# Will this change to a Trainium2 kernel pass its check?

The kernel runs 3 model parts in a row (persimmon, moonl, qwen317) on the 8 cores of one Trainium2 chip. It is written with Tile and Bass and kept as a source tree under src/, which a build step joins into one file. The check builds it, runs it in the instruction-level simulator with the race detector on, and compares the outputs with a reference. The source before the change passes.

## The change

~~~diff
--- a/src/common/exchange.py
+++ b/src/common/exchange.py
@@ -38,7 +38,7 @@
         for lo, hi, tile in chunks:
             last = ex.gather(tile[:], own[:, lo * n : hi * n])
     return chunks, last
-def to_rank0(ctx, stream, pieces, whole, behind=None, then=lambda: None):
+def to_rank0(ctx, stream, pieces, whole, behind=None, own=lambda: None, then=lambda: None):
     tc = ctx.tc
     with tc.collective(replica_groups=GROUP, shared_outs=[whole], sems=1, stream=stream) as cc:
         (got,) = cc.sems
@@ -52,22 +52,23 @@
             else:
                 total = sum(bin(get_cc_xor_peer_info(arm.logical + r, r).peer_dma_mask).count("1") for r in range(1, CORES))
                 cc.wait_entry_barrier(synchronizes=[whole])
-                for slot, mine in pieces:
-                    sent.append(ctx.nc.gpsimd.dma_start(out=slot(0), in_=mine))
+                own()
                 cc.wait_inc(got, total * len(pieces), acquire=[whole])
                 then()
             for send in sent if behind is not None else ():
                 order.after(ctx, send, behind, "others have the DMA engines")
 def publish(ctx, name, n, y, blocks, behind=None):
-    count = sum(hi - lo for lo, hi in blocks)
-    whole, at, pieces, stores = ctx.nc.dram_tensor(f"whole_{name}", [count, CORES, OWN, y.shape[-1]], BF), 0, [], []
+    count, half = sum(hi - lo for lo, hi in blocks), y.shape[-1] // 2
+    whole, at, pieces, own, stores = ctx.nc.dram_tensor(f"whole_{name}", [count, CORES, OWN, y.shape[-1]], BF), 0, [], [], []
     for lo, hi in blocks:
-        part = whole[at : at + hi - lo]
-        one = hi - lo == 1
-        pieces.append((lambda rank, part=part, one=one: part[0, rank] if one else part[:, rank], y[OWN * lo : OWN * hi, :]))
-        out, rows, half = ctx.outs[n][128 * lo : 128 * hi, :], part.rearrange("i r j f -> (i r j) f"), y.shape[-1] // 2
-        stores += [(out[:, a : a + half], rows[:, a : a + half]) for a in (0, half)]
+        part, mine = whole[at : at + hi - lo], y[OWN * lo : OWN * hi, :]
+        one, out = hi - lo == 1, ctx.outs[n][128 * lo : 128 * hi, :].rearrange("(i r j) f -> i r j f", r=CORES, j=OWN)
+        pieces.append((lambda rank, part=part, one=one: part[0, rank] if one else part[:, rank], mine))
+        own.append((out[0, 0] if one else out[:, 0], mine))
+        for cols in (slice(0, half), slice(half, 2 * half)):
+            stores.append(tuple(t[:, 1:, :, cols].rearrange("i r j f -> i (r j) f") for t in (out, part)))
         at += hi - lo
     flat = whole[:, :, :, :].rearrange("i r j f -> (i r j) f")
-    to_rank0(ctx, f"publish_{name}", pieces, flat, behind, lambda: [ctx.nc.sync.dma_start(out=out, in_=in_) for out, in_ in stores])
+    copy = lambda pairs: [ctx.nc.sync.dma_start(out=out, in_=in_) for out, in_ in pairs]
+    to_rank0(ctx, f"publish_{name}", pieces, flat, behind, lambda: copy(own), lambda: copy(stores))
 
--- a/src/common/places.py
+++ b/src/common/places.py
@@ -49,7 +49,7 @@
     "k_past": (4, A + 10, W + 106.5, W + 84, W + 110.5), "v_past": (16, W),
     "q_kT": (8, W + 16, A + 24), "q_w_qkv": (16, W + 60), "q_w_o": (8, W + 76),
     "q_x_own": (0.75, A + 9.25), "q_mine": (1 / 32, A + 9), "q_xT_own": (0.375, W + 119), "q_xT": _const(4000, 3072), "q_yT": (0.375, W + 119.5),
-    "q_sqT": (3, W + 121), "q_h": (3, W + 31), "q_part": (1, W + 35), "q_arrived": (8, W + 36), "q_y2": (1, W + 44), "q_one": (0.125, W + 45),
+    "q_sqT": (3, W + 121), "q_h": (4, W + 31), "q_part": (1, W + 35), "q_arrived": (8, W + 36), "q_y2": (1, W + 44), "q_one": (0.125, W + 45),
     "q_qk": (1, W + 45.125), "q_u": (1, W + 46.125), "q_t": (1, W + 28), "q_sq2": (1, W + 29), "q_qkv": (0.75, W + 30),
     "q_qm": (1, A + 10), "q_p": (1, A + 11), "q_pT": (1, A + 12), "q_dot": (0.5, A + 13), "q_fresh": (0.0625, A + 13.5),
     "q_mix": (0.1875, A + 13.625),
--- a/src/qwen317/heads.py
+++ b/src/qwen317/heads.py
@@ -2,11 +2,10 @@
 from src.common.arena import Banks
 from src.common.types import ACT, ALU, BF, F32
 from src.qwen317 import config as c
-from src.qwen317.take import BLOCKS
 def project(ctx, plan):
     ps = Banks(ctx, "q_qkv", [4]).next([c.ROWS, 4, c.HEAD], F32)
     for k in range(c.KT):
-        ctx.nc.tensor.matmul(ps[:], plan.h[:, k % BLOCKS, :], plan.w_qkv[:, k, :], start=k == 0, stop=k == c.KT - 1)
+        ctx.nc.tensor.matmul(ps[:], plan.h[:, k, :], plan.w_qkv[:, k, :], start=k == 0, stop=k == c.KT - 1)
     return ps
 def norm_and_turn(ctx, plan, ps):
     nc, one = ctx.nc, plan.one
--- a/src/qwen317/loads.py
+++ b/src/qwen317/loads.py
@@ -70,7 +70,4 @@
             lo, other = 64 * half, 64 - 64 * half
             nc.vector.scalar_tensor_tensor(plan.table[:, n, 1, lo : lo + 64], raw[:, 1, lo : lo + 64], factor * (2 * half - 1),
                                            raw[:, 2 + n, other : other + 64], ALU.mult, ALU.mult)
-def gain(ctx, plan):
-    for k in range(c.KT):
-        ctx.nc.vector.tensor_scalar_mul(plan.w_qkv[:, k, :], plan.w_qkv[:, k, :], ctx.const.col("qwen317_g_a", k))
 
--- a/src/qwen317/out.py
+++ b/src/qwen317/out.py
@@ -6,6 +6,9 @@
 HALF = 256
 def _quarters():
     return [(a, half, slice(16 - 16 * half, 48 - 16 * half)) for half in range(2) for a in range(4)]
+def prepare(ctx, plan):
+    plan.parts = ctx.tile("q_arrived", [P, CORES, HALF], BF)
+    ctx.nc.vector.memset(plan.parts[:], 0.0)
 def begin(ctx, plan, y1):
     plan.part_ps = Banks(ctx, "q_o", [3]).next([P, HALF], F32)
     for a, half, window in _quarters():
@@ -19,18 +22,17 @@
             lo, at = 512 * a + HALF * half, window.start + 32 * d
             nc.tensor.matmul(ps[32 * a : 32 * a + 32, :], plan.mix[:, at : at + 32], plan.w_o[:, d, lo : lo + HALF],
                              start=False, stop=d == 1 and half == 1)
-    part = ctx.tile("q_part", [P, HALF], BF)
-    nc.scalar.copy(part[:], ps[:])
-    plan.parts = ctx.tile("q_arrived", [P, CORES, HALF], BF)
-    exchange.gather(ctx, "out", plan.parts[:], part[:])
+    plan.part = ctx.tile("q_part", [P, HALF], BF)
+    nc.scalar.copy(plan.part[:], ps[:])
+    exchange.to_rank0(ctx, "out", [(lambda rank: plan.parts[:, rank, :], plan.part[:])], plan.parts[:])
 def store(ctx, plan):
     nc = ctx.nc
     y = Banks(ctx, "q_y2", [0]).next([P, HALF], F32)
     for r in range(CORES):
-        nc.tensor.matmul(y[:], ctx.const.ident[:], plan.parts[:, r, :], start=r == 0, stop=r == CORES - 1)
+        nc.tensor.matmul(y[:], ctx.const.ident[:], plan.parts[:, r, :] if r else plan.part[:], start=r == 0, stop=r == CORES - 1)
     y2 = ctx.tile("q_y2", [P, HALF], BF)
     nc.vector.tensor_copy(y2[:], y[:])
-    for n, (a, half, _) in enumerate(_quarters()):
-        lo, row = 512 * a + HALF * half, 32 * a + 16 * half
-        (nc.sync, nc.scalar)[n % 2].dma_start(out=ctx.outs[2][:, lo : lo + HALF], in_=y2[row : row + 16, :])
+    out = ctx.outs[2].rearrange("b (a h c) -> a h b c", a=4, h=2)
+    for lo, queue in ((0, nc.sync), (2, nc.scalar)):
+        queue.dma_start(out=out[lo : lo + 2], in_=y2[32 * lo : 32 * lo + 64, :])
 
--- a/src/qwen317/take.py
+++ b/src/qwen317/take.py
@@ -22,19 +22,19 @@
     nc.vector.scalar_tensor_tensor(own[:], ps[:], 0.5, plan.residual[:], ALU.mult, ALU.add)
     plan.arrived = exchange.gather(ctx, "take", plan.xT[:], own[:].rearrange("p k b -> p (k b)"))
 def total(ctx, plan):
-    nc, n, half = ctx.nc, BLOCKS * c.BATCH, BLOCKS // 2
+    nc, n = ctx.nc, BLOCKS * c.BATCH
     ps = Banks(ctx, "q_x", [4]).next([P, n], F32)
     for r in range(CORES):
         nc.tensor.matmul(ps[:], ctx.const.ident[:], plan.xT[:, r, :], start=r == 0, stop=r == CORES - 1)
     y = ctx.tile("q_yT", [P, n], BF)
-    plan.h, plan.squares = (ctx.tile(name, [P, BLOCKS, c.ROWS], BF) for name in ("q_h", "q_sqT"))
+    plan.h, plan.squares = ctx.tile("q_h", [P, c.KT, c.ROWS], BF), ctx.tile("q_sqT", [P, BLOCKS, c.ROWS], BF)
     nc.vector.tensor_copy(y[:], ps[:])
-    by_block = y[:].rearrange("p (k b) -> p k b", b=c.BATCH).unsqueeze(2)
-    spread = lambda tile, lo, hi: (tile[:, lo:hi, :].rearrange("p k (r b) -> p k r b", b=c.BATCH),
-                                   by_block[:, lo:hi].broadcast_to([P, hi - lo, c.ROWS // c.BATCH, c.BATCH]))
-    for lo in (0, half):
-        nc.vector.tensor_copy(*spread(plan.h, lo, lo + half))
-    nc.scalar.activation(*spread(plan.squares, 0, BLOCKS), ACT.Square)
+    by_block, times = y[:].rearrange("p (k b) -> p k b", b=c.BATCH), c.ROWS // c.BATCH
+    for k in range(c.KT):
+        nc.vector.tensor_scalar_mul(plan.h[:, k, :].rearrange("p (r b) -> p r b", b=c.BATCH),
+                                    by_block[:, k % BLOCKS, :].unsqueeze(1).broadcast_to([P, times, c.BATCH]), ctx.const.col("qwen317_g_a", k))
+    nc.scalar.activation(plan.squares[:].rearrange("p k (r b) -> p k r b", b=c.BATCH),
+                         by_block.unsqueeze(2).broadcast_to([P, BLOCKS, times, c.BATCH]), ACT.Square)
 def norm(ctx, plan):
     nc, sums = ctx.nc, Banks(ctx, "q_ss", [5]).next([c.ROWS, 1], F32)
     one = plan.one = ctx.tile("q_one", [c.ROWS, 32], F32)
--- a/src/schedule.py
+++ b/src/schedule.py
@@ -94,7 +94,7 @@
     m_down.begin(ctx, before)
     with ctx.tc.manual_schedule(engines=ENGINES):
         take.part(ctx, plan, before.hid, before.w_down)
-        q_loads.gain(ctx, plan)
+        out.prepare(ctx, plan)
         m_down.tile(ctx, before, 4)
         m_down.tile(ctx, before, 0)
         take.total(ctx, plan)
~~~

## Review

The diff enlarges q_h at W + 31 from 3 to 4 units, next to q_part at W + 35, and moves the allocation of q_arrived at W + 36 earlier. What is the unit, which tiles does the table in src/common/places.py place over those offsets, and what are A and W?

~~~text
$ cat -n src/common/places.py | sed -n '1,80p'
1	SBUF_KB = 207.5
2	W, A = 16.5, 145.0
3	def _const(byte, size):
4	    return (size / 1024, byte / 1024)
5	CONST = {
6	    "ident": _const(0, 256), "mask": _const(256, 256), "ones": _const(512, 256), "pick": _const(768, 32),
7	    "first_rows": _const(8096, 4096),
8	    "vec": _const(800, 480), "eps": (32 / 1024, 1280 / 1024, 1312 / 1024), "own16": _const(1344, 32), "own": _const(1376, 192),
9	    "source": _const(9248, 96), "vec_rows": _const(1632, 256), "vec_raw": _const(1888, 256), "pick_i": _const(2848, 1152),
10	    "stats": (160 / 1024, *((2144 + 160 * i) / 1024 for i in range(4))),
11	    "rows": _const(4000, 4096),
12	    "x_own": _const(8096, 4096),
13	    "q_raw": _const(8096, 1024), "own_row": _const(9120, 64), "head": _const(9184, 32), "head_block": _const(9216, 32),
14	    "table": _const(12192, 3072), "swing": _const(15264, 1536),
15	    "m_turn_k": _const(12192, 512), "m_turn_q": _const(12704, 512), "m_cs": _const(13216, 256),
16	    "q_table": _const(13472, 2048), "of_batch": _const(15520, 1024),
17	}
18	PERSIMMON = {
19	    "w_qk_in": (4, *(W + 24 + 4 * n for n in range(4))), "w_v_in": (4, W + 40, W + 44), "w_qkv": (24, W),
20	    "w_o": (16, *(W + 24 + 16 * a for a in range(4))),
21	    "w_up": (16, *(W + 88.5 + 16 * m for m in range(2))),
22	    "w_down": (8, W, W + 8, W + 16, W + 120.5),
23	    "h": (24, A), "b_qkv": (1.5, A + 59.5), "bias": (1.5, W + 124.5), "moments": (1 / 32, 1568 / 1024, 1600 / 1024, 2784 / 1024, 2816 / 1024), "b_col": (1, A + 57),
24	    "x_half": (2, W + 88.5, W + 90.5), "x": (4, *(W + 92.5 + 4 * i for i in range(5))), "n1": (4, *(W + 112.5 + 4 * i for i in range(3))),
25	    "qT": (6, A + 24), "kT": (3, A + 30), "v": (3, A + 33), "sq": (2, A + 36), "qn": (2, A + 38, A + 40), "turned": (1, A + 42, A + 43),
26	    "tmp": (2, A + 44), "p": (1.5, A + 47, A + 48.5, A + 50), "pT": (1.5, A + 51.5, A + 53, A + 54.5),
27	    "one": (1 / 32, *(A + 56 + i / 32 for i in range(15))), "mix_out": (3, A + 56.5), "mix_in": (3, A + 59.5),
28	    "cs": (0.375, A + 46), "gain_swap": (0.125, A + 46.375), "gains": (0.25, A + 46.5), "gain_row": (0.25, A + 46.75),
29	    "shift": (1 / 32, A + 56.5 - 1 / 32), "minus_mean": (1 / 32, A + 46.75), "unit": (0.1875, A + 46.5), "shift_row": (0.75, W + 126.5),
30	    "sq2": (3, A + 51), "x1_hi": (3, A + 56.5), "x1_lo": (3, A + 32), "mean2": (0.375, A + 45), "root2": (0.375, A + 45.375),
31	    "x1": (8, A + 24), "h2": (3, A + 36), "h2_all": (9, A, A + 3, A + 9, A + 15),
32	    "hid": (12, A + 39), "relu": (1.5, A + 51, A + 52.5, A + 54), "y0": (4, A + 51),
33	    "part": (6, A + 56, A + 32), "arrived": (6, *(A + 6 * a for a in range(4))),
34	}
35	MOONL = {
36	    "m_w_q": (54, W + 24), "m_w_kv": (10.5, W + 78),
37	    "m_w_lift": (18, W + 88.5), "m_w_kT": (9, W + 106.5),
38	    "m_w_o": (12, W, W + 12, A + 39),
39	    "m_w_gu": (24, W + 24), "m_w_down": (12, W + 48),
40	    "m_n1": (3, W + 115.5), "m_h": (2, W + 118.5), "m_lat_own": (1, W + 120.5), "m_lat": (5, A), "m_latT": (5, A + 5),
41	    "m_qT": (2, A + 10), "m_rot": (1.5, A + 12), "m_t1": (3, A + 13.5), "m_t2": (3, W + 121.5), "m_rotT": (1, W + 124.5),
42	    "m_qL": (5.75, A + 32), "m_p": (1.25, A + 56, A + 57.25, A + 58.5), "m_pT": (2, A + 18, A + 20), "m_mixL": (5.75, A + 24),
43	    "m_mixT": (2, A + 30), "m_one": (1 / 32, *(A + 55 + i / 32 for i in range(16))), "m_sq": (1, A + 38),
44	    "m_x3": (6, A + 32), "m_h3": (2, A), "m_sqT": (2, A + 2), "m_x3_hi": (2, A + 4), "m_x3_lo": (2, A + 6), "m_root": (0.5, A + 8), "m_h3_all": (7.5, W + 88.5, W + 91, W + 96),
45	    "m_hid": (5, A + 44), "m_th": (1.25, A + 10, A + 11.25), "m_gate": (1.25, A + 12.5, A + 13.75),
46	    "m_part": (3, W + 103.5, W + 88.5, A + 55, A + 58, W + 91.5), "m_arrived": (3, A, A + 3, A + 6, A + 16, A + 19), "m_y1": (3, W + 116),
47	}
48	QWEN = {
49	    "k_past": (4, A + 10, W + 106.5, W + 84, W + 110.5), "v_past": (16, W),
50	    "q_kT": (8, W + 16, A + 24), "q_w_qkv": (16, W + 60), "q_w_o": (8, W + 76),
51	    "q_x_own": (0.75, A + 9.25), "q_mine": (1 / 32, A + 9), "q_xT_own": (0.375, W + 119), "q_xT": _const(4000, 3072), "q_yT": (0.375, W + 119.5),
52	    "q_sqT": (3, W + 121), "q_h": (3, W + 31), "q_part": (1, W + 35), "q_arrived": (8, W + 36), "q_y2": (1, W + 44), "q_one": (0.125, W + 45),
53	    "q_qk": (1, W + 45.125), "q_u": (1, W + 46.125), "q_t": (1, W + 28), "q_sq2": (1, W + 29), "q_qkv": (0.75, W + 30),
54	    "q_qm": (1, A + 10), "q_p": (1, A + 11), "q_pT": (1, A + 12), "q_dot": (0.5, A + 13), "q_fresh": (0.0625, A + 13.5),
55	    "q_mix": (0.1875, A + 13.625),
56	}
57	PLACES = CONST | PERSIMMON | MOONL | QWEN
~~~

The table gives W = 16.5 and A = 145.0, likely in KB. q_h now ends at W + 35, exactly where q_part begins. The place of q_arrived is W + 36 to W + 44, inside that of m_w_gu, W + 24 to W + 48, and q_arrived is now taken and cleared before take.total. Hazards so far: q_arrived over a live m_w_gu, and the engine order. What does src/schedule.py put before and after out.prepare?

~~~text
$ cat -n src/schedule.py | sed -n '50,129p'
50	    return finish, later
51	def load_ahead(ctx, before, plan, a):
52	    if a:
53	        ctx.stream.hold(before.sent[a])
54	        m_loads.o(ctx, plan, a - 1)
55	    if a == 1:
56	        m_loads.turn_lift(ctx, plan)
57	def moonl_begins(ctx, before, plan, a):
58	    plan.y0 = before.y
59	    if a < latent.CHUNKS:
60	        latent.squares(ctx, plan, a)
61	    if a == latent.CHUNKS - 1:
62	        latent.norm(ctx, plan)
63	def moonl(ctx, plan, after, finish_before):
64	    latent.turn_own(ctx, plan)
65	    latent.project(ctx, plan)
66	    with ctx.tc.manual_schedule(engines={mybir.EngineType.PE}):
67	        query.run(ctx, plan, lambda: latent.turn_all(ctx, plan))
68	        finish_before()
69	    ctx.stream.hold(plan.lat_arrived)
70	    keys = [q_loads.keys(ctx, quarter) for quarter in range(4)]
71	    m_loads.gate_up(ctx, plan)
72	    m_loads.down(ctx, plan)
73	    q_loads.weights(ctx, after, "q")
74	    m_attention.run(ctx, plan)
75	    m_attention.lift(ctx, plan)
76	    ctx.stage()
77	    m_oproj.run(ctx, plan)
78	    ctx.stage()
79	    ring = Banks(ctx, "kT", [2, 3])
80	    for quarter in range(4):
81	        q_loads.turn_keys(ctx, after, quarter, keys[quarter], ring)
82	    ctx.stage()
83	    take.prepare(ctx, after, plan.x3_hi, plan.x3_lo)
84	    ctx.stage()
85	    ctx.stream.hold(plan.hg_arrived)
86	    exchange.publish(ctx, "0", 0, plan.y0, [(0, p.TILES)], plan.hg_arrived)
87	    q_loads.weights(ctx, after, "kv")
88	    q_loads.values(ctx, after)
89	    q_loads.output(ctx, after)
90	    m_up.run(ctx, plan)
91	    ctx.stage()
92	def moonl_ends_and_qwen(ctx, before, plan):
93	    ctx.const.log_and_exp(ctx)
94	    m_down.begin(ctx, before)
95	    with ctx.tc.manual_schedule(engines=ENGINES):
96	        take.part(ctx, plan, before.hid, before.w_down)
97	        q_loads.gain(ctx, plan)
98	        m_down.tile(ctx, before, 4)
99	        m_down.tile(ctx, before, 0)
100	        take.total(ctx, plan)
101	        ps = q_heads.project(ctx, plan)
102	        take.norm(ctx, plan)
103	        q_heads.norm_and_turn(ctx, plan, ps)
104	        m_down.send(ctx, before, "m_down", (4, 0), ctx.trigger)
105	        m_down.tile(ctx, before, 1)
106	        m_down.send(ctx, before, "m_down_2", (1,))
107	        q_attention.queries(ctx, plan)
108	        last = m_down.collect(ctx, before, (4,))
109	        s = q_attention.scores(ctx, plan)
110	        q_attention.softmax(ctx, plan, s)
111	        last()
112	        m_down.tile(ctx, before, 2, ("act",))
113	        m_down.tile(ctx, before, 3, ("act",))
114	        m_down.send(ctx, before, "m_down_3", (2, 3))
115	        m_down.collect(ctx, before, (0, 1))()
116	        exchange.publish(ctx, "1_a", 1, before.y, [(0, 2), (4, 5)])
117	        out.begin(ctx, plan, before.y)
118	        q_attention.mix(ctx, plan)
119	        out.send(ctx, plan)
120	        m_down.collect(ctx, before, (2, 3))()
121	        exchange.publish(ctx, "1_b", 1, before.y, [(2, 4)])
122	        warm.pe(ctx, 8, before.w_down[:, 0, :512], 2)
123	        out.store(ctx, plan)
124	def run(ctx):
125	    first, second = Persimmon(), Moonl()
126	    finish, third = persimmon(ctx, first, second)
127	    moonl(ctx, second, third, finish)
128	    moonl_ends_and_qwen(ctx, second, third)
~~~

The table showed the overlap of q_arrived with m_w_gu but not the transport. The diff sends the Qwen output through exchange.to_rank0 in place of exchange.gather. In src/common/exchange.py, which barrier, count and order does to_rank0 have?

~~~text
$ cat -n src/common/exchange.py | sed -n '1,74p'
1	from concourse import mybir
2	from concourse.replica_groups import get_cc_xor_peer_info
3	from src.common import order
4	from src.common.types import BF, CORES, GROUP, OWN, P
5	class Exchange:
6	    def __init__(self, ctx, outs, stream):
7	        self.ctx = ctx
8	        self.block = ctx.tc.collective(replica_groups=GROUP, shared_outs=outs, sems=len(outs), stream=stream)
9	    def __enter__(self):
10	        self.handle, self.sent = self.block.__enter__(), 0
11	        return self
12	    def __exit__(self, *error):
13	        return self.block.__exit__(*error)
14	    def _send(self, out, in_, **pattern):
15	        cc, sem = self.handle, self.handle.sems[self.sent]
16	        self.sent += 1
17	        inc = cc.remote_dma_broadcast_einops(out, in_, remote_sem=sem, **pattern)
18	        self.trigger = cc.last_trigger
19	        return cc.wait_inc(sem, inc, acquire=[out])
20	    def gather(self, out, in_, pattern="R p f -> S p R f", **sizes):
21	        return self._send(out, in_, repeat=pattern, sizes=sizes or None)
22	    def scatter(self, out, in_, pattern="R p S f -> S p R f", **sizes):
23	        return self._send(out, in_, rearrange=pattern, sizes=sizes or None)
24	def gather(ctx, stream, out, in_, pattern="R p f -> S p R f", **sizes):
25	    with Exchange(ctx, [out], stream) as ex:
26	        wait = ex.gather(out, in_, pattern, **sizes)
27	    ctx.trigger = ex.trigger
28	    return wait
29	def scatter(ctx, stream, out, in_, pattern="R p S f -> S p R f", **sizes):
30	    with Exchange(ctx, [out], stream) as ex:
31	        wait = ex.scatter(out, in_, pattern, **sizes)
32	    ctx.trigger = ex.trigger
33	    return wait
34	def gather_chunks(ctx, stream, place, own, n, counts):
35	    cuts = [sum(counts[:k]) for k in range(len(counts) + 1)]
36	    chunks = [(lo, hi, ctx.tile(place, [P, CORES, (hi - lo) * n], BF)) for lo, hi in zip(cuts, cuts[1:])]
37	    with Exchange(ctx, [tile[:] for _, _, tile in chunks], stream) as ex:
38	        for lo, hi, tile in chunks:
39	            last = ex.gather(tile[:], own[:, lo * n : hi * n])
40	    return chunks, last
41	def to_rank0(ctx, stream, pieces, whole, behind=None, then=lambda: None):
42	    tc = ctx.tc
43	    with tc.collective(replica_groups=GROUP, shared_outs=[whole], sems=1, stream=stream) as cc:
44	        (got,) = cc.sems
45	        for arm in tc.SwitchCoreId([mybir.EngineType.Pool, mybir.EngineType.SP], n=128):
46	            rank, sent = arm.logical % CORES, []
47	            if rank:
48	                peer = get_cc_xor_peer_info(arm.logical, rank)
49	                for slot, mine in pieces:
50	                    sent.append(cc.remote_dma(slot(rank), mine, remote_sem=got, pid=peer.peer_pid, routing_id=peer.peer_routing_id,
51	                                              dma_engine_mask=peer.peer_dma_mask))
52	            else:
53	                total = sum(bin(get_cc_xor_peer_info(arm.logical + r, r).peer_dma_mask).count("1") for r in range(1, CORES))
54	                cc.wait_entry_barrier(synchronizes=[whole])
55	                for slot, mine in pieces:
56	                    sent.append(ctx.nc.gpsimd.dma_start(out=slot(0), in_=mine))
57	                cc.wait_inc(got, total * len(pieces), acquire=[whole])
58	                then()
59	            for send in sent if behind is not None else ():
60	                order.after(ctx, send, behind, "others have the DMA engines")
61	def publish(ctx, name, n, y, blocks, behind=None):
62	    count = sum(hi - lo for lo, hi in blocks)
63	    whole, at, pieces, stores = ctx.nc.dram_tensor(f"whole_{name}", [count, CORES, OWN, y.shape[-1]], BF), 0, [], []
64	    for lo, hi in blocks:
65	        part = whole[at : at + hi - lo]
66	        one = hi - lo == 1
67	        pieces.append((lambda rank, part=part, one=one: part[0, rank] if one else part[:, rank], y[OWN * lo : OWN * hi, :]))
68	        out, rows, half = ctx.outs[n][128 * lo : 128 * hi, :], part.rearrange("i r j f -> (i r j) f"), y.shape[-1] // 2
69	        stores += [(out[:, a : a + half], rows[:, a : a + half]) for a in (0, half)]
70	        at += hi - lo
71	    flat = whole[:, :, :, :].rearrange("i r j f -> (i r j) f")
72	    to_rank0(ctx, f"publish_{name}", pieces, flat, behind, lambda: [ctx.nc.sync.dma_start(out=out, in_=in_) for out, in_ in stores])
~~~

In src/common/exchange.py the rank 0 arm calls wait_entry_barrier at line 54, while the other arms go straight to remote_dma at lines 50-51. src/schedule.py places m_up.run at line 90, before the take.part and gain lines 96-97. Which library lines define the entry barrier, its release, and the waits of remote_dma?

~~~text
$ grep -rnE 'entry_barrier|synchronizes|def remote_dma|def wait_inc|def SwitchCoreId|shared_outs' lib/concourse
(library or docs, not printed)
~~~

The schedule showed q_loads.gain at src/schedule.py line 97, which the change removes. Which lines across src/ use q_arrived, m_w_gu, q_h, plan.parts, plan.h, gain or qwen317_g_a, and is the gain used elsewhere?

~~~text
$ grep -rnE 'q_arrived|m_w_gu|"q_h"|plan\.parts|plan\.h\b|gain\(|qwen317_g_a|plan\.w_gu|to_rank0|vec_rows|def tile' src
src/main.py:8:def tile_stack_persimmon_moonl_qwen317_kernel(tc, ins, outs):
src/qwen317/loads.py:73:def gain(ctx, plan):
src/qwen317/loads.py:75:        ctx.nc.vector.tensor_scalar_mul(plan.w_qkv[:, k, :], plan.w_qkv[:, k, :], ctx.const.col("qwen317_g_a", k))
src/qwen317/take.py:30:    plan.h, plan.squares = (ctx.tile(name, [P, BLOCKS, c.ROWS], BF) for name in ("q_h", "q_sqT"))
src/qwen317/take.py:36:        nc.vector.tensor_copy(*spread(plan.h, lo, lo + half))
src/qwen317/heads.py:9:        ctx.nc.tensor.matmul(ps[:], plan.h[:, k % BLOCKS, :], plan.w_qkv[:, k, :], start=k == 0, stop=k == c.KT - 1)
src/qwen317/out.py:24:    plan.parts = ctx.tile("q_arrived", [P, CORES, HALF], BF)
src/qwen317/out.py:25:    exchange.gather(ctx, "out", plan.parts[:], part[:])
src/qwen317/out.py:30:        nc.tensor.matmul(y[:], ctx.const.ident[:], plan.parts[:, r, :], start=r == 0, stop=r == CORES - 1)
src/moonl/latent.py:21:    plan.h = ctx.tile("m_h", [P, c.KT, n], BF)
src/moonl/latent.py:22:    turn.with_gain(ctx, Banks(ctx, "m_turn", [6, 7]), plan.n1, lambda k: plan.h[:, k, :], "moonl_g_a")
src/moonl/latent.py:27:        nc.tensor.matmul(ps[:], plan.h[:, k, :], plan.w_kv[:, k, :], start=k == 0, stop=k == c.KT - 1)
src/moonl/down.py:9:    plan.y, plan.parts = ctx.tile("m_y1", [c.MY_TOKENS, c.WIDTH], BF), {}
src/moonl/down.py:11:def tile(ctx, plan, i, engines=("act", "dve")):
src/moonl/down.py:25:    plan.parts[i] = part
src/moonl/down.py:29:            ex.scatter(plan.arrived[i][:], plan.parts[i][:], "R (S j) f -> S (R j) f", j=OWN)
src/moonl/query.py:12:                nc.tensor.matmul(ps[:, h, :], plan.w_q[:, k, lo + h, : c.NOPE], plan.h[:, k, :], start=k == 0, stop=k == c.KT - 1)
src/moonl/query.py:20:            nc.tensor.matmul(ps[:], plan.h[:, k, :], plan.w_q[:, k, lo:hi, c.NOPE :], start=k == 0, stop=k == c.KT - 1)
src/moonl/up.py:25:                        last = nc.tensor.matmul(y[:], plan.w_gu[:, part, k, 128 * m : 128 * m + 128], h4[:, 4 * half : 4 * half + 4, k - lo, :],
src/moonl/up.py:30:        s.finish([plan.w_gu, *(h for _, _, h in plan.hg)], "full")
src/moonl/loads.py:20:    plan.w_gu = ctx.tile("m_w_gu", [P, 2, c.KT, c.MY_HIDDEN], BF)
src/moonl/loads.py:21:    ctx.stream.load(plan.w_gu, *((plan.w_gu[:, n], ctx.ins[f"moonl_w_{name}"].rearrange("(k p) c -> p k c", p=P))
src/moonl/oproj.py:38:                    nc.scalar.mul(own[:, STEP * b + a, :], y[:, a, :], gain(STEP * b + a))
src/moonl/oproj.py:45:            nc.vector.scalar_tensor_tensor(own[:, c.KT - STEP + a, :], y[:, a, :], gain(c.KT - STEP + a), root[:], ALU.mult, ALU.mult)
src/schedule.py:97:        q_loads.gain(ctx, plan)
src/common/turn.py:10:def with_gain(ctx, ring, rows, put, gain, bias=None, step=4):
src/common/ctx.py:10:    def tile(self, name, shape, dtype):
src/common/arena.py:14:    def tile(self, name, shape, dtype):
src/common/consts.py:6:BLOCKS = [("persimmon_g_m", 16), ("persimmon_b_m", 16), ("persimmon_b_up", 8), ("moonl_g_c", 3), ("moonl_g_m", 12), ("qwen317_g_a", 16)]
src/common/consts.py:54:        self.rows, n = ctx.tile("vec_rows", [sum(n for _, n in BLOCKS), P], BF), 0
src/common/places.py:9:    "source": _const(9248, 96), "vec_rows": _const(1632, 256), "vec_raw": _const(1888, 256), "pick_i": _const(2848, 1152),
src/common/places.py:39:    "m_w_gu": (24, W + 24), "m_w_down": (12, W + 48),
src/common/places.py:52:    "q_sqT": (3, W + 121), "q_h": (3, W + 31), "q_part": (1, W + 35), "q_arrived": (8, W + 36), "q_y2": (1, W + 44), "q_one": (0.125, W + 45),
src/common/exchange.py:41:def to_rank0(ctx, stream, pieces, whole, behind=None, then=lambda: None):
src/common/exchange.py:72:    to_rank0(ctx, f"publish_{name}", pieces, flat, behind, lambda: [ctx.nc.sync.dma_start(out=out, in_=in_) for out, in_ in stores])
src/persimmon/attention.py:32:    plan.h = ctx.tile("h", [P, c.KT, c.TOKENS], BF)
src/persimmon/qkv.py:32:            self.ctx.nc.tensor.matmul((self.qk, self.v)[part][:], self.plan.h[:, k, tokens], self.plan.w_qkv[:, lo:hi, k, :],
src/persimmon/ln1.py:31:    evac.copy(ctx, plan.h[:, 8 * half : 8 * half + 8, 128 * i : 128 * i + 128], ps[:], on=on)
~~~

In these lines src/qwen317/heads.py line 9 multiplies plan.h with Qwen's plan.w_qkv, and q_h has one place in the table. Which instructions does the collective block emit at entry, on every core, before an arm sends, and what release of shared_outs do peers wait for?

~~~text
$ cat -n lib/concourse/tile.py | sed -n '690,769p'
(library or docs, not printed)
~~~

Does remote_dma in the collective block wait for the entry barrier by itself, as the arms of to_rank0 with rank above 0 do not call wait_entry_barrier?

~~~text
$ cat -n lib/concourse/tile.py | sed -n '860,939p'
(library or docs, not printed)
~~~

The grep showed plan.w_gu released by s.finish at src/moonl/up.py line 30, after the matmul at line 25. Which engine order does finish name, and what ends the life of m_w_gu, whose bytes q_arrived and q_h take?

~~~text
$ cat -n src/moonl/up.py | sed -n '1,60p'
1	from src.common.arena import Banks
2	from src.common.pipeline import Pipeline
3	from src.common.types import ACT, ALU, BF, CORES, F32, OWN, P
4	from src.moonl import config as c
5	RING, SLOTS = 6, 2
6	def run(ctx, plan):
7	    nc, n = ctx.nc, c.MY_TOKENS
8	    plan.hid = ctx.tile("m_hid", [P, c.HT, c.TILES, CORES, OWN], BF)
9	    ring = Banks(ctx, "m_gu", range(2, 2 + RING))
10	    banks = [ring.next([P, 4, n], F32) for _ in range(RING)]
11	    ths, gates = ([ctx.tile(name, [P, 4, n], F32) for _ in range(SLOTS)] for name in ("m_th", "m_gate"))
12	    pairs = [(m, half) for m in range(c.HT) for half in range(2)]
13	    with Pipeline(ctx, "m_up", ("full", "act", "mid", "dve")).section() as s:
14	        for group in (pairs[: RING // 2], *([pair] for pair in pairs[RING // 2 :])):
15	            ys = {}
16	            for m, half in group:
17	                at = pairs.index((m, half))
18	                s.wait("tensor", "dve", at - RING // 2 + 1)
19	                for part in range(2):
20	                    ys[m, half, part] = banks[(2 * at + part) % RING]
21	            for lo, hi, h in plan.hg:
22	                h4 = h[:].rearrange("p r (k t) -> p r k t", t=n)
23	                for (m, half, part), y in ys.items():
24	                    for k in range(lo, hi):
25	                        last = nc.tensor.matmul(y[:], plan.w_gu[:, part, k, 128 * m : 128 * m + 128], h4[:, 4 * half : 4 * half + 4, k - lo, :],
26	                                                start=k == 0, stop=k == c.KT - 1)
27	                    if hi == c.KT:
28	                        full = s.add("full", last)
29	                        _finish(ctx, plan, s, m, half, part, y, full, ths, gates)
30	        s.finish([plan.w_gu, *(h for _, _, h in plan.hg)], "full")
31	        s.finish([plan.hid, *banks, *ths, *gates], "dve")
32	def _finish(ctx, plan, s, m, half, part, y, full, ths, gates):
33	    nc, pair = ctx.nc, s.count["dve"]
34	    th, gate = ths[pair % SLOTS], gates[pair % SLOTS]
35	    if part == 0:
36	        s.wait("act", "full", full)
37	        s.wait("act", "dve", pair - SLOTS + 1)
38	        s.wait("dve", "act", s.add("act", nc.scalar.activation(th[:], y[:], ACT.Tanh, scale=0.5)))
39	        s.add("mid", nc.vector.scalar_tensor_tensor(gate[:], th[:], 1.0, y[:], ALU.add, ALU.mult))
40	        return
41	    out = plan.hid[:, m, :, 4 * half : 4 * half + 4, :].rearrange("p i r j -> p r i j")
42	    g4, u4 = (t.rearrange("p r (i j) -> p r i j", j=OWN) for t in (gate[:], y[:]))
43	    s.wait("dve", "full", full)
44	    s.wait("dve", "mid", s.count["mid"])
45	    for a in range(4):
46	        last = nc.vector.tensor_tensor(out[:, a], g4[:, a], u4[:, a], ALU.mult)
47	    s.add("dve", last)
~~~

m_up reads m_w_gu with tensor.matmul and releases it at the "full" count, ahead of take.part; the later take of q_arrived at line 97 is written after that release. Do lines 940 to 1019 of lib/concourse/tile.py make each arm's send wait?

~~~text
$ cat -n lib/concourse/tile.py | sed -n '940,1019p'
(library or docs, not printed)
~~~

The read of src/moonl/up.py showed the release of m_w_gu but not how Tile lets the Pool send of a switch arm wait. Which lines of lib/concourse/tile.py define remote_dma, wait_entry_barrier and the once-only wait, and which build the entry signals from shared_outs?

~~~text
$ grep -rnE 'def (remote_dma|wait_entry_barrier|_entry_barrier_wait_once|collective|_signal|__getattr__)|_entry_barrier_wait_once\(|barrier_signals|synchronizes=.*shared_outs|join pads' lib/concourse/tile.py
(library or docs, not printed)
~~~

In lines 940 to 1019 of lib/concourse/tile.py, a broadcast carries the entry-barrier wait if no operation of its collective came before it in the same basic block. The grep pointed to remote_dma at 1108 and its own such wait at 1136. Is it the same there?

~~~text
$ cat -n lib/concourse/tile.py | sed -n '1108,1140p'
(library or docs, not printed)
~~~

The grep pointed to the entry signals at lines 2436 to 2527 of lib/concourse/tile.py. Does rank 0's signal wait for its earlier memset of q_arrived, so that no peer's write can come before the memset has ended?

~~~text
$ cat -n lib/concourse/tile.py | sed -n '2460,2538p'
(library or docs, not printed)
~~~

remote_dma calls the once-only entry barrier wait, lib/concourse/tile.py line 1136, and the step-0 signal releases shared_aps unless siblings is set, line 2487; they likely include q_arrived; the increment and the slice check in the lower layer were not shown. The increment of remote_dma, the compared ranks and the definition of ENGINES stayed unread. Does the changed kernel pass the check?

## Verdict

1. The change applies the Qwen gain to q_h instead of w_qkv, sends the output parts to rank 0, and stores rank 0's own publish piece directly.
2. Memory: q_h ends at W + 31 + 4 = W + 35, where q_part starts. q_arrived, W + 36 to W + 44, and q_h lie inside m_w_gu, W + 24 to W + 48. src/moonl/up.py line 30 releases m_w_gu at "full", and m_up.run (src/schedule.py line 90) precedes prepare (line 97). No other tile used there at that time was found in the table.
3. Race of peers' writes with the memset: gather had an entry barrier; to_rank0 has one too. remote_dma takes its wait in each arm that sends (lib/concourse/tile.py line 1136), and the signal releases shared_aps unless siblings is set (line 2487), likely after the memset.
4. Unwritten slots: ranks above 0 read zeros from the memset. Rank 0 reads its part directly and slots 1 to 7 after wait_inc. publish now copies only 1: from whole, so its unwritten slot 0 is not read.
5. Order: rank 0's own copy waits for y, as the send did; its order behind hg_arrived, whose stated reason is "others have the DMA engines", is dropped; likely no deadlock.
6. Open: the semaphore increment of an SBUF remote_dma, and whether ranks above 0 are compared. outs 0 is already written at rank 0 alone, so likely not. The weightiest risk, step 3, comes out ordered.

Forecast: passes.

## The check

~~~text
tile_stack_persimmon_moonl_qwen317.py: 46 modules, 1798 lines
Relative error of output 0 in the simulator: 4.107e-03
Relative error of output 1 in the simulator: 5.474e-03
Relative error of output 2 in the simulator: 5.837e-03
1 passed
~~~

## What the pass rests on

The run answered that the changed kernel passes, with relative error 5.837e-03 in output 2. to_rank0 sends peers' parts to rank 0, so the memset is the likely writer of plan.parts on ranks 1 to 7, while store reads slots 1 to 7 on each rank. What does the check say when that memset is taken away?

The memset in out.prepare fills q_arrived on each rank. In to_rank0 the arms of ranks 1 to 7 send into rank 0's memory and receive nothing, yet out.store on those ranks multiplies plan.parts slots 1 to 7 with the identity matrix. Without the memset those bytes of W + 36 to W + 44 were last written through m_w_gu, W + 24 to W + 48, so the simulator should stop on a read of bytes that belong to another tensor.

~~~diff
--- a/src/qwen317/out.py
+++ b/src/qwen317/out.py
@@ -8,7 +8,6 @@
     return [(a, half, slice(16 - 16 * half, 48 - 16 * half)) for half in range(2) for a in range(4)]
 def prepare(ctx, plan):
     plan.parts = ctx.tile("q_arrived", [P, CORES, HALF], BF)
-    ctx.nc.vector.memset(plan.parts[:], 0.0)
 def begin(ctx, plan, y1):
     plan.part_ps = Banks(ctx, "q_o", [3]).next([P, HALF], F32)
     for a, half, window in _quarters():
~~~

~~~text
tile_stack_persimmon_moonl_qwen317.py: 46 modules, 1797 lines
E   concourse.bass_interp.WorkerFailure: Worker process crashed during simulation: 2 (exit code 1), 3 (exit code 1), 4 (exit code 1), 6 (exit code 1), 7 (exit code 1), 8 (exit code 1)
E   Worker 2 raised RuntimeError: Attempt to read data for sbuf tensor q_arrived_4506 (id: 311) accessed memory that's potentially conflicting with
E     - m_w_gu_3264 (debug: Some(OpDebugInfo(OpDebugInfoData { op_name: None, tensorizer_id: None, filename: Some("tile_stack_persimmon_moonl_qwen317.py"), lineno: Some(82), bass_funcname: Some("common_arena__Arena.tile"), kernel_name: Some("test_tile_stack_persimmon_moonl_qwen317:timed_kernel"), 
E    [len(self.mem_ids) = 333]
E   caused by RuntimeError: in instruction I-5627: OpDebugInfo(OpDebugInfoData { op_name: None, tensorizer_id: None, filename: Some("tile_stack_persimmon_moonl_qwen317.py"), lineno: Some(1651), bass_funcname: Some("qwen317_out__store"), kernel_name: Some("test_tile_stack_persimmon_moonl_qwen317:timed_kernel"), 
E   (The other workers' errors are in this exception's `raised`, and on stderr.)
1 failed
~~~

## Why

In the changed kernel, exchange.to_rank0 sends the parts of ranks 1 to 7 into q_arrived on rank 0, while out.store in src/qwen317/out.py has the tensor engine read slots 1 to 7 on every rank. On the other ranks, the memset in out.prepare writes those slots. With that memset removed, worker 2 (core 1) stopped in out.store on a read of q_arrived potentially conflicting with m_w_gu, whose place contains that of q_arrived. The full change passed. The runs do not isolate the entry barrier, the arrival count or the larger q_h.

Slots 1 to 7 of q_arrived, read in out.store, were filled by exchange.gather in the source before the change and by the memset, with arrivals on rank 0, in the version that passed; with the memset removed, worker 2's read failed.

Read before the verdict: src/common/places.py:1-80, src/schedule.py:50-129, src/common/exchange.py:1-74, lib/concourse/tile.py:690-769, lib/concourse/tile.py:860-939, src/moonl/up.py:1-60, lib/concourse/tile.py:940-1019, lib/concourse/tile.py:1108-1140, lib/concourse/tile.py:2460-2538.
